# Will this change to a Trainium2 kernel pass its check?

The kernel runs 3 model parts in a row (stable3, qwenmoe, mobilellm) on the 8 cores of one Trainium2 chip. It is written with Tile and Bass and kept as a source tree under src/, which a build step joins into one file. The check builds it, runs it in the instruction-level simulator with the race detector on, and compares the outputs with a reference. The source before the change passes.

## The change

~~~diff
--- a/src/common/arena.py
+++ b/src/common/arena.py
@@ -3,13 +3,13 @@
 from src.common.kit import BF16, F32
 FIXED = {
     "tab32": ([128, WIDTH], F32), "tab16": ([128, WIDTH], BF16), "place": ([128, 4, 96], BF16), "minus_half": ([128, 12], F32),
-    "gain2": ([128, 16], F32), "gates": ([128, 4, 96], F32), "ga": ([128, 2], F32), "gm": ([128, 2], F32), "turn": ([128, 128], BF16),
+    "gain2": ([128, 16], F32), "gates": ([128, 4, 96], F32), "ga": ([128, 2], F32), "gm": ([128, 2], F32), "turn": ([128, 2, 2, 64], BF16),
     "stat": ([128, 64], F32),
     "x_all": ([96, 2560], BF16), "hid1": ([128, 7, 96], BF16), "y0": ([128, 512], BF16), "hid2": ([128, 12, 96], BF16),
     "y0_0": ([96, 512], BF16), "y0_1": ([96, 512], BF16), "y0_2": ([96, 512], BF16), "y0_3": ([96, 512], BF16), "part_o": ([96, 512], BF16),
     "got2": ([96, 896], BF16), "gots": ([96, 4, 144], BF16), "y1r": ([48, 2, 144], BF16), "got_o": ([96, 512], BF16), "y1b": ([64, 448], BF16), "y0r": ([32, 512], BF16),
     "qkv_tail": ([16, 1920], BF16), "xt": ([128, 2, 48], BF16), "xm": ([128, 2, 48], F32), "xg": ([128, 2, 48], BF16), "sq3": ([128, 2, 48], F32),
-    "p": ([128, 193], F32), "pb": ([128, 193], BF16), "pt": ([96, 2, 128], BF16), "dg": ([128, 120], BF16), "pn": ([6, 120], BF16),
+    "p": ([128, 194], F32), "pb": ([128, 4, 2, 48], BF16), "pt": ([96, 4, 128], BF16), "dg": ([128, 120], BF16), "pn": ([6, 120], BF16),
     "mt": ([64, 18, 6], BF16), "x2": ([128, 2, 48], F32), "sq4": ([128, 2, 48], F32),
     "pay": ([128, 2, 48], BF16), "ss_row": ([1, 48], F32), "rdiag": ([48, 48], F32), "r4": ([128, 48], F32), "gate4": ([128, 144], F32), "up4": ([128, 144], F32),
     "silu4": ([128, 144], F32), "hid4": ([128, 3, 48], BF16), "y2": ([48, 144], BF16),
@@ -20,7 +20,7 @@
 ZONES = {
     "low": {
         "z1": (0, [96, 2560], BF16), "ht1": (5120, [128, 20, 96], BF16), "silu1": (8960, [128, 672], F32), "part1": (11648, [96, 2048], BF16),
-        "kt": (0, [128, 18, 194], BF16), "sparse": (7008, [128, 18 * 38], BF16), "pq": (11840, [112, 962], BF16),
+        "kt": (0, [128, 36, 97], BF16), "even": (7008, [128, 36 * 32], BF16), "odd": (9312, [128, 36 * 32], BF16), "pq": (11840, [112, 962], BF16),
     },
     "high": {
         "turn_parts": (1408, [128, 2, 128], F32), "place32": (4480, [128, 4, 96], F32),
--- a/src/common/consts.py
+++ b/src/common/consts.py
@@ -1,5 +1,5 @@
 import numpy as np
-MAIN = {"ident": 128, "fold12": 32, "own6": 6}
+MAIN = {"ident": 128, "fold12": 32, "own6": 6, "parity": 2}
 SMALL = {"fold6": 32, "rows18": 128}
 MADE = {"ones": 128, "eighth": 96, "twice48": 48}
 AT, WIDTH = {}, 0
@@ -16,6 +16,7 @@
         "ident": p == q,
         "fold12": (p // 48 * 6 + p % 6 == q) & (p < 96),
         "own6": scored(p, q),
+        "parity": p % 32 // 3 % 2 == q,
         "fold6": p % 6 == q % 32,
         "rows18": scored(q, p % 6),
     }
--- a/src/common/vectors.py
+++ b/src/common/vectors.py
@@ -22,7 +22,7 @@
     nc, mem, pool = kit.nc, kit.mem, kit.lines["pool"]
     for ap in (kit.c32["ones"], kit.c16["ones"]):
         pool.inc(nc.gpsimd.memset(ap, 1.0))
-    for name in ("ga", "gm"):
+    for name in ("ga", "gm", "turn"):
         pool.inc(nc.gpsimd.memset(mem[name][:], 0.0))
     pool.wait(nc.gpsimd, pool.inc(nc.gpsimd.memset(mem["place32"][:], 0.0)))
     core = nc.gpsimd.partition_id()
@@ -60,7 +60,10 @@
             nc.vector.tensor_copy(out=mem[("ga", "gm")[c // 2]][:n, c % 2:c % 2 + 1], in_=bank[TURN][:n, 64 + c:65 + c])
         nc.vector.tensor_copy(out=mem["gain2"][:].rearrange("p (c j) -> p c j", j=4), in_=bank[TURN][:, 80:96].rearrange("p (j c) -> p c j", j=4))
         dve.wait(nc.vector, made)
-        dve.inc(nc.vector.tensor_tensor(out=mem["turn"][:], in0=parts[:, 0], in1=parts[:, 1], op=ALU.add))
+        for g in range(2):
+            own = slice(64 * g, 64 * g + 64)
+            twice = [parts[own, k, own].rearrange("p (o f) -> p o f", o=1).broadcast_to([64, 2, 64]) for k in range(2)]
+            dve.inc(nc.vector.tensor_tensor(out=mem["turn"][own, g], in0=twice[0], in1=twice[1], op=ALU.add))
         pe.wait(nc.scalar, third)
         act.inc(nc.scalar.copy(out=mem["gates"][:, 0:3, :].rearrange("p e t -> p (e t)"), in_=bank[GATES][:, 0:288]))
         lines["place"].wait(nc.scalar, lines["place"].total)
--- a/src/mobilellm/attend.py
+++ b/src/mobilellm/attend.py
@@ -1,30 +1,30 @@
 from src.common.evacuate import deal, ends
 from src.common.lines import section
 from src.mobilellm import queries, softmax
-from src.mobilellm.config import E, FLIP, MIX, PAIRS, PN, ROT, SCORES, SEQ, SS, V, row_of
+from src.mobilellm.config import E, FLIPS, MIX, PN, ROT, SCORES, SEQ, SLOTS, SS, V, row_of
 def mix(kit, shown):
     nc, mem, stream = kit.nc, kit.mem, kit.stream
     v = stream.wait(nc.tensor, "mo_v0")
-    shown[0][0].wait(nc.tensor, shown[0][1])
     ps = mem.bank[MIX]
-    for i in range(PAIRS):
-        for g in range(2):
-            for s in range(2):
-                nc.tensor.matmul(ps[64 * g:64 * g + 64, 3 * i:3 * i + 3], lhsT=v[:, 2 * i + g, E * s:E * s + E],
-                                 rhs=mem["pt"][:, s, row_of(i) + 3 * g:row_of(i) + 3 * g + 3], start=i == 0 and s == 0, stop=False,
-                                 skip_group_check=True, tile_position=(0, 64 * g))
-    shown[1][0].wait(nc.tensor, shown[1][1])
-    pn = mem["pn"][:, 0:108].rearrange("c (b g h) -> c g b h", b=SEQ, g=6)
-    cols = ps[:, 0:54].rearrange("p (b m h) -> p m b h", b=SEQ, m=3)
+    for x in range(SLOTS):
+        if x % 2 == 0:
+            shown[x // 2][0].wait(nc.tensor, shown[x // 2][1])
+        for c, m, d in ((c, m, d) for c in range(3) for m in range(3) for d in range(2)):
+            i, at = 3 * (2 * c + d) + m, 18 * c + 6 * m
+            nc.tensor.matmul(ps[64 * d:64 * d + 64, at:at + 6], lhsT=v[:, i, E * x:E * x + E], rhs=mem["pt"][:, x, row_of(i):row_of(i) + 6],
+                             start=x == at == 0, stop=False, skip_group_check=True, tile_position=(0, 64 * d))
+    shown[2][0].wait(nc.tensor, shown[2][1])
+    pn = mem["pn"][:, 0:108].rearrange("q (c d n h) -> q d n c h", c=3, d=2, n=6)
+    cols = ps[:, 0:54].rearrange("p (c n h) -> p n c h", c=3, n=6)
     for n in range(6):
-        m, g = divmod(n, 2)
-        mm = nc.tensor.matmul(cols[64 * g:64 * g + 64, m], lhsT=mem["v_new"][:SEQ, E * n:E * n + E], rhs=pn[:, n], start=False, stop=n >= 4,
-                              skip_group_check=True, tile_position=(0, 64 * g))
+        for d in range(2):
+            mm = nc.tensor.matmul(cols[64 * d:64 * d + 64, n], lhsT=mem["v_new"][:SEQ, E * n:E * n + E], rhs=pn[:, d, n], start=False, stop=n == 5,
+                                  skip_group_check=True, tile_position=(0, 64 * d))
     stream.free(mm, "mo_v0")
-    cols = ps[:, 0:54].rearrange("p (b m h) -> p m h b", b=SEQ, m=3)
-    heads = mem["mt"][:].rearrange("p (m g h) b -> p m g h b", m=3, g=2)
+    cols = ps[:, 0:54].rearrange("p (c k) -> p k c", c=3)
+    heads = mem["mt"][:].rearrange("p k (c d) -> p d k c", c=3)
     done = (kit.lines["freed"], stream.count_of("mo_v0"))
-    return deal(kit, [(*done, heads[:, :, g], cols[64 * g:64 * g + 64]) for g in range(2)])
+    return deal(kit, [(*done, heads[:, d], cols[64 * d:64 * d + 64]) for d in range(2)])
 def run(kit):
     mem = kit.mem
     with section(kit, "mo_attend") as sec:
@@ -33,8 +33,8 @@
         queries.values(kit, tokens_rooted)
         kit.fill.take(5)
         shown = softmax.turn(kit, *softmax.probabilities(kit, scored, rooted))
-        names = ("gq", "stat", "v_new", "qt", "turn", "sparse", "kt", "p", "pb", "pt", "dg", "pn", "mt", "tab16", "tab32", "minus_half")
+        names = ("gq", "stat", "v_new", "qt", "turn", "even", "odd", "kt", "p", "pb", "pt", "dg", "pn", "mt", "tab16", "tab32", "minus_half")
         mixed = mix(kit, shown)
         kit.fill.ends(sec)
-        ends(sec, mixed, *(mem[t] for t in names), *(mem.bank[b] for b in {V, SS, FLIP, ROT, SCORES, MIX, PN}))
+        ends(sec, mixed, *(mem[t] for t in names), *(mem.bank[b] for b in {V, SS, *FLIPS, ROT, SCORES, MIX, PN}))
 
--- a/src/mobilellm/config.py
+++ b/src/mobilellm/config.py
@@ -4,7 +4,8 @@
 HEADS_ALL = GROUPS * HEADS
 PAIRS = SEQ * GROUPS // 2
 BAND = 5
-PITCH = 38
+PITCH = 32
+SLOTS = 4
 KEYS = 193
 NEW = 96
 TILES = 9
@@ -21,6 +22,7 @@
 KEY_FLIP = ((0, 1), (3, 4))
 KEY_PARTS = (10, 8)
 V, SS, FLIP, ROT, SCORES, MIX, PN = 1, 2, 4, 7, 0, 2, 1
+FLIPS = (4, 3)
 def both(ap):
     return ap[:, 0:128].rearrange("p (i t) -> p i t", i=2)[:, :, 0:48]
 def loads_project(ins):
@@ -32,12 +34,12 @@
         at += width
     return out
 def loads_past(ins, name):
-    src, out, first = ins[f"mobilellm_{name}_past"].rearrange("b g (p h) e -> p (b g) (h e)", h=2), [], 0
+    src, out, first = ins[f"mobilellm_{name}_past"][:, :, :, :].flatten().rearrange("(i p f) -> p i f", p=96, f=SLOTS * E), [], 0
     for n, pairs in enumerate(KEY_PARTS if name == "k" else (PAIRS,)):
-        step, rows = (pairs, 2 * pairs) if name == "k" else (pairs // 2, 2 * pairs)
-        out.append(Load(f"mo_{name}{n}", [96, rows, 128], lambda t, first=first, step=step, rows=rows:
-                        [(t[:, i:i + step], src[:, first + i:first + i + step]) for i in range(0, rows, step)]))
-        first += rows
+        step = pairs // 2
+        out.append(Load(f"mo_{name}{n}", [96, pairs, SLOTS * E], lambda t, first=first, step=step, pairs=pairs:
+                        [(t[:, i:i + step], src[:, first + i:first + i + step]) for i in range(0, pairs, step)]))
+        first += pairs
     return out
 def loads_out(ins):
     src = ins["mobilellm_w_o"].rearrange("(k p) n -> p k n", p=E)
--- a/src/mobilellm/keys.py
+++ b/src/mobilellm/keys.py
@@ -12,18 +12,17 @@
             m = min(BANK, count - first)
             ps = mem.bank[KEY_FLIP[part][n]][:].bitcast(BF16)
             for i in range(first, first + m):
-                for half in range(2):
-                    at = 192 * (i - first) + 96 * half
-                    for g in range(2):
-                        op = nc.tensor.transpose(ps[64 * g:64 * g + 64, at:at + 96], raw[:, 2 * i + g, E * half:E * half + E],
-                                                 kit.c16["ident"][:96, 0:96], tile_position=(0, 64 * g))
+                for t in range(2):
+                    at = 192 * (i - first) + 96 * t
+                    op = nc.tensor.transpose(ps[:, at:at + 96], raw[:, i, 2 * E * t:2 * E * t + 2 * E], kit.c16["ident"][:96, 0:96])
             if first + m == count:
                 stream.free(op, load)
                 done = (kit.lines["freed"], stream.count_of(load))
             else:
                 done = (pe, pe.inc(op))
-            src = ps[:, 0:192 * m].rearrange("p (i h s) -> p i h s", i=m, h=2)
-            dst = mem["kt"][:, begin + first:begin + first + m, 0:2 * (NEW + 1)].rearrange("p i (h s) -> p i h s", h=2)[:, :, :, 0:NEW]
-            shown += deal(kit, [(*done, dst, src)], ("dve", "act")[n])
+            src = ps[:, 0:192 * m].rearrange("p (i t g s) -> p g i t s", i=m, t=2, g=2)
+            at = slice(begin + first, begin + first + m)
+            dst = mem["kt"][:].rearrange("p (i g) c -> p g i c", g=2)[:, :, at, 0:NEW].rearrange("p g i (t s) -> p g i t s", t=2)
+            shown += deal(kit, [(*done, dst[:, g], src[:, g]) for g in range(2)], ("dve", "act")[n])
         ends(sec, shown, mem["kt"], mem["tab16"], *(mem.bank[b] for b in KEY_FLIP[part]))
 
--- a/src/mobilellm/queries.py
+++ b/src/mobilellm/queries.py
@@ -36,16 +36,20 @@
 def rotate(kit, turned):
     nc, mem, pe, dve = kit.nc, kit.mem, kit.lines["pe"], kit.lines["dve"]
     dve.wait(nc.tensor, turned)
-    rotated = pe.inc(nc.tensor.matmul(mem.bank[ROT][:, 0:72], lhsT=mem["turn"][:], rhs=mem["qt"][:].rearrange("p j c b -> p (j c b)"),
-                                      start=True, stop=True))
+    for g in range(2):
+        mm = nc.tensor.matmul(mem.bank[ROT][:, 72 * g:72 * g + 72], lhsT=mem["turn"][:, g].rearrange("p d e -> p (d e)"),
+                              rhs=mem["qt"][:].rearrange("p j c b -> p (j c b)"), start=True, stop=True)
+    rotated = pe.inc(mm)
     summed = sums(kit)
-    rot = mem.bank[ROT][:, 0:72].rearrange("p (j c b) -> p j c b", j=3, c=4)
+    rot = mem.bank[ROT][:, 0:144].rearrange("p (g m c b) -> p g m c b", g=2, m=3, c=4)
     shown = []
-    for g, name in enumerate(("dve", "act")):
-        rows = slice(64 * g, 64 * g + 64)
-        sparse = mem["sparse"][rows].rearrange("p (b m w) -> p b m w", b=SEQ, m=3)[:, :, :, 3 * g:3 * g + 3]
-        new = mem["kt"][rows].rearrange("p (b m) s -> p b m s", b=SEQ)[:, :, :, NEW]
-        shown += deal(kit, [(pe, rotated, sparse, rot[rows, :, 0:3, :].rearrange("p h m b -> p b m h")),
-                            (pe, rotated, new, rot[rows, :, 3, :].rearrange("p m b -> p b m"))], name)
+    for half, (name, buffer) in enumerate((("dve", "even"), ("act", "odd"))):
+        rows = slice(64 * half, 64 * half + 64)
+        sparse = mem[buffer][rows].rearrange("p (b m g w) -> p g b m w", b=SEQ, m=3, g=2)
+        jobs = [(pe, rotated, sparse[:, g, :, :, 0:3], rot[rows, g, :, 0:3, :].rearrange("p m h b -> p b m h")) for g in range(2)]
+        if half == 0:
+            new = mem["kt"][rows].rearrange("p (b m g) s -> p g b m s", b=SEQ, m=3)[:, :, :, :, NEW]
+            jobs.append((pe, rotated, new, rot[rows, :, :, 3, :].rearrange("p g m b -> p g b m")))
+        shown += deal(kit, jobs, name)
     return shown, *scales(kit, summed)
 
--- a/src/mobilellm/softmax.py
+++ b/src/mobilellm/softmax.py
@@ -1,16 +1,18 @@
 from src.common.evacuate import deal
 from src.common.flip import flip
 from src.common.kit import ACT, ALU, AX
-from src.mobilellm.config import BAND, FLIP, KEYS, NEW, PAIRS, PITCH, PN, ROT, SCORES, SEQ
+from src.mobilellm.config import BAND, FLIPS, KEYS, NEW, PAIRS, PITCH, PN, SCORES, SEQ
 def scores(kit, ready):
     nc, mem = kit.nc, kit.mem
     for line, count in ready:
         line.wait(nc.tensor, count)
-    for r in range(BAND):
+    halves = (("even", 0, NEW + 1), ("odd", NEW + 1, NEW))
+    for r, g, half in ((r, g, half) for r in range(BAND) for g in range(2) for half in halves):
         for i in range(r, PAIRS, BAND):
-            a, first = i // BAND, PITCH * i - 6 * r
-            mm = nc.tensor.matmul(mem.bank[SCORES][32 * a:32 * a + 32, 0:KEYS], lhsT=mem["sparse"][:, first:first + 32], rhs=mem["kt"][:, i, 0:KEYS],
-                                  start=r == 0, stop=i + BAND >= PAIRS or r == BAND - 1, skip_group_check=True, tile_position=(0, 32 * a))
+            a, first, (name, at, width) = i // BAND, PITCH * (2 * i + g) - 6 * r - 3 * g, half
+            mm = nc.tensor.matmul(mem.bank[SCORES][32 * a:32 * a + 32, at:at + width], lhsT=mem[name][:, first:first + 32],
+                                  rhs=mem["kt"][:, 2 * i + g, 0:width], start=r == g == at, stop=g == 1 and (i + BAND >= PAIRS or r == BAND - 1),
+                                  skip_group_check=True, tile_position=(0, 32 * a))
     return kit.lines["pe"].inc(mm)
 def compact(ap):
     return ap.rearrange("p (a w) -> p a w", a=4)[:, :, 0:6 * BAND]
@@ -24,24 +26,32 @@
     dve.wait(nc.vector, dve.inc(nc.vector.reduce_max(out=st[:, 49:50], in_=sc[:, 0:KEYS], axis=AX.X)))
     low = dve.inc(nc.vector.tensor_scalar(out=st[:, 50:51], in0=st[:, 49:50], scalar1=st[:, 48:49], scalar2=-1.0, op0=ALU.mult, op1=ALU.mult))
     dve.wait(nc.scalar, low)
-    raised = act.inc(nc.scalar.activation(out=p[:], in_=sc[:, 0:KEYS], func=ACT.Exp, bias=st[:, 50:51], scale=st[:, 48:49],
+    raised = act.inc(nc.scalar.activation(out=p[:, 0:KEYS], in_=sc[:, 0:KEYS], func=ACT.Exp, bias=st[:, 50:51], scale=st[:, 48:49],
                                           accum_out=st[:, 51:52]))
     act.wait(nc.vector, raised)
     dve.wait(nc.vector, dve.inc(nc.vector.reciprocal(out=st[:, 52:53], in_=st[:, 51:52])))
-    scaled = dve.inc(nc.vector.tensor_scalar(out=mem["pb"][:], in0=p[:], scalar1=st[:, 52:53], scalar2=None, op0=ALU.mult))
+    shares = dve.inc(nc.vector.tensor_scalar(out=st[:, 53:55], in0=kit.c32["parity"], scalar1=st[:, 52:53], scalar2=None, op0=ALU.mult))
+    past = p[:].rearrange("p (s w) -> p s w", s=2)[:, :, 0:NEW].rearrange("p s (t q) -> p t s q", t=2)
+    own = mem["pb"][:].rearrange("p (t s) g q -> p g t s q", t=2)
+    dve.wait(nc.vector, shares)
+    dve.wait(nc.scalar, shares)
+    scaled = [(dve, dve.inc(nc.vector.tensor_scalar(out=own[:, 0], in0=past, scalar1=st[:, 53:54], scalar2=None, op0=ALU.mult))),
+              (act, act.inc(nc.scalar.activation(out=own[:, 1], in_=past, func=ACT.Copy, scale=st[:, 54:55])))]
     diag = dve.inc(nc.vector.tensor_scalar(out=mem["dg"][:].rearrange("p (a w) -> p a w", a=4), in0=compact(kit.c16["ident"]), scalar1=p[:, NEW:NEW + 1], scalar2=st[:, 52:53],
                                            op0=ALU.mult, op1=ALU.mult))
     return scaled, diag
 def turn(kit, scaled, diag):
     nc, mem, pe, dve = kit.nc, kit.mem, kit.lines["pe"], kit.lines["dve"]
-    dve.wait(nc.tensor, scaled)
-    op, ps = flip(kit, FLIP, [mem["pb"][:, (NEW + 1) * s:(NEW + 1) * s + 96] for s in range(2)], 128)
-    flipped = pe.inc(op)
+    for line, count in scaled:
+        line.wait(nc.tensor, count)
+    jobs = []
+    for n, b in enumerate(FLIPS):
+        op, ps = flip(kit, b, [mem["pb"][:, x].rearrange("p g q -> p (g q)") for x in (2 * n, 2 * n + 1)], 128)
+        jobs.append((pe, pe.inc(op), mem["pt"][:, 2 * n:2 * n + 2], ps[:96, 0:256].rearrange("p (s r) -> p s r", s=2)))
     dve.wait(nc.tensor, diag)
     spread = pe.inc(nc.tensor.matmul(mem.bank[PN][:SEQ, 0:120], lhsT=kit.c16["own6"], rhs=mem["dg"][:], start=True, stop=True))
     kit.fill.take(1)
-    shown = deal(kit, [(pe, flipped, mem["pt"][:], ps[:96, 0:256].rearrange("p (s r) -> p s r", s=2)),
-                       (pe, spread, mem["pn"][:], mem.bank[PN][:SEQ, 0:120])])
+    shown = deal(kit, [*jobs, (pe, spread, mem["pn"][:], mem.bank[PN][:SEQ, 0:120])])
     nc.scalar.preload_act_table(ACT.Silu)
     return shown
 
--- a/src/qwenmoe/layer.py
+++ b/src/qwenmoe/layer.py
@@ -2,12 +2,14 @@
 from src.common.evacuate import ends
 from src.common.lines import section
 from src.common.warm import warm
+from src.mobilellm.config import NEW
 from src.qwenmoe import down, experts, scale, tokens
 from src.qwenmoe.config import DOWN_A, DOWN_B, EXPERTS, ROWS, UP
 def run(kit, upto):
     nc, mem, lines, dve = kit.nc, kit.mem, kit.lines, kit.lines["dve"]
     with section(kit, "qwenmoe") as sec:
-        sec.ends(lines["pool"], lines["pool"].inc(nc.gpsimd.memset(mem["sparse"][:], 0.0)), mem["sparse"])
+        for name, ap in (("even", mem["even"][:]), ("odd", mem["odd"][:]), ("kt", mem["kt"][:, :, NEW])):
+            sec.ends(lines["pool"], lines["pool"].inc(nc.gpsimd.memset(ap, 0.0)), mem[name])
         kit.stream.issue(upto)
         down.seed_a(kit, 0)
         warm(kit, DOWN_B[1], 28)
--- a/src/stable3/layer.py
+++ b/src/stable3/layer.py
@@ -37,6 +37,6 @@
         for name in ("rows", "gates_in", "qkv_tail"):
             sec.ends(lines["small"], lines["small"].total, mem[name])
         sec.ends(lines["place"], lines["place"].total, mem["place32"])
-        for name in ("tab16", "tab32", "place32", "ga", "gm"):
+        for name in ("tab16", "tab32", "place32", "ga", "gm", "turn"):
             sec.ends(pool, pool.total, mem[name])
 
~~~

## Review

The change moves the mobilellm keys, scores and value mix to a new layout. This look opens the arena: where do kt, even, odd, pq and their neighbours lie, and how are addresses assigned?

~~~text
$ cat -n src/common/arena.py | sed -n '1,80p'
1	from contextlib import ExitStack
2	from src.common.consts import WIDTH
3	from src.common.kit import BF16, F32
4	FIXED = {
5	    "tab32": ([128, WIDTH], F32), "tab16": ([128, WIDTH], BF16), "place": ([128, 4, 96], BF16), "minus_half": ([128, 12], F32),
6	    "gain2": ([128, 16], F32), "gates": ([128, 4, 96], F32), "ga": ([128, 2], F32), "gm": ([128, 2], F32), "turn": ([128, 128], BF16),
7	    "stat": ([128, 64], F32),
8	    "x_all": ([96, 2560], BF16), "hid1": ([128, 7, 96], BF16), "y0": ([128, 512], BF16), "hid2": ([128, 12, 96], BF16),
9	    "y0_0": ([96, 512], BF16), "y0_1": ([96, 512], BF16), "y0_2": ([96, 512], BF16), "y0_3": ([96, 512], BF16), "part_o": ([96, 512], BF16),
10	    "got2": ([96, 896], BF16), "gots": ([96, 4, 144], BF16), "y1r": ([48, 2, 144], BF16), "got_o": ([96, 512], BF16), "y1b": ([64, 448], BF16), "y0r": ([32, 512], BF16),
11	    "qkv_tail": ([16, 1920], BF16), "xt": ([128, 2, 48], BF16), "xm": ([128, 2, 48], F32), "xg": ([128, 2, 48], BF16), "sq3": ([128, 2, 48], F32),
12	    "p": ([128, 193], F32), "pb": ([128, 193], BF16), "pt": ([96, 2, 128], BF16), "dg": ([128, 120], BF16), "pn": ([6, 120], BF16),
13	    "mt": ([64, 18, 6], BF16), "x2": ([128, 2, 48], F32), "sq4": ([128, 2, 48], F32),
14	    "pay": ([128, 2, 48], BF16), "ss_row": ([1, 48], F32), "rdiag": ([48, 48], F32), "r4": ([128, 48], F32), "gate4": ([128, 144], F32), "up4": ([128, 144], F32),
15	    "silu4": ([128, 144], F32), "hid4": ([128, 3, 48], BF16), "y2": ([48, 144], BF16),
16	    "gotf": ([96, 4, 144], BF16), "gq": ([48, 1922], BF16), "mt_all": ([64, 8, 108], BF16), "ss_all": ([8, 48], F32), "h4a": ([128, 8, 48], BF16),
17	    "h4b": ([128, 48], BF16), "got4": ([96, 4, 144], BF16),
18	    "out0b": ([96, 512], BF16), "out1": ([96, 1152], BF16), "out1b": ([96, 896], BF16), "out2": ([48, 1152], BF16),
19	}
20	ZONES = {
21	    "low": {
22	        "z1": (0, [96, 2560], BF16), "ht1": (5120, [128, 20, 96], BF16), "silu1": (8960, [128, 672], F32), "part1": (11648, [96, 2048], BF16),
23	        "kt": (0, [128, 18, 194], BF16), "sparse": (7008, [128, 18 * 38], BF16), "pq": (11840, [112, 962], BF16),
24	    },
25	    "high": {
26	        "turn_parts": (1408, [128, 2, 128], F32), "place32": (4480, [128, 4, 96], F32),
27	        "silu2": (0, [128, 2, 288], F32), "tmp2": (2304, [128, 288], F32), "gs2": (3456, [128, 288], F32), "rdiag2": (4608, [96, 96], F32),
28	    },
29	    "rows": {
30	        "vec_in": (0, [10, 512], BF16), "rows": (2560, [4, 864], BF16), "gates_in": (4288, [96, 3], BF16), "vec1f": (4320, [128, 2, 20], F32),
31	        "v_new": (768, [32, 384], BF16), "qt": (1536, [128, 3, 4, 6], BF16),
32	    },
33	    "parts": {
34	        "got1": (0, [96, 2048], BF16), "sq2": (0, [96, 2048], BF16),
35	        "part_a0": (0, [112, 576], BF16), "part_a1": (1152, [112, 576], BF16), "part_b": (2304, [96, 896], BF16),
36	    },
37	    "tokens": {"ht2": (0, [128, 16, 96], BF16), "part4": (768, [112, 576], BF16)},
38	}
39	RING = 118 * 1024
40	def size_of(shape, dtype):
41	    n = 4 if dtype == F32 else 2
42	    for d in shape[1:]:
43	        n *= d
44	    return -(-n // 32) * 32
45	class Arena:
46	    def __init__(self, nc):
47	        self.nc, self.stack, self.t = nc, ExitStack(), {}
48	        self.start = -(-nc.sbuf_base // 32) * 32
49	        at = 0
50	        for name, (shape, dtype) in FIXED.items():
51	            self.put(name, shape, dtype, at)
52	            at += size_of(shape, dtype)
53	        for uses in ZONES.values():
54	            for name, (offset, shape, dtype) in uses.items():
55	                self.put(name, shape, dtype, at + offset)
56	            at += max(offset + size_of(shape, dtype) for offset, shape, dtype in uses.values())
57	        self.ring_at = at
58	        self.total = at + RING
59	        self.fence = self.stack.enter_context(nc.sbuf_tensor("arena", [128, self.total // 2], BF16))
60	        self.bank = [self.stack.enter_context(nc.psum_tensor(f"bank{i}", [128, 512], F32)) for i in range(8)]
61	    def put(self, name, shape, dtype, at):
62	        self.t[name] = self.nc.alloc_sbuf_tensor_at(name, shape, dtype, offset=self.start + at)
63	        return self.t[name]
64	    def __getitem__(self, name):
65	        return self.t[name]
~~~

The arena places kt at low offset 0 (18 x 194 x 2 = 6984 bytes, unchanged), even at 7008, odd at 9312 to 11616, inside silu1 (8960 to 11648) and below pq at 11840. The hazards are odd over silu1, the kt memset over z1, the turn memset against its vector write, and bank 3. Where does vectors.py order the memsets?

~~~text
$ cat -n src/common/vectors.py | sed -n '1,80p'
1	from src.common.consts import MAIN_W, SMALL_W
2	from src.common.kit import ALU, ds
3	from src.common.lines import section
4	from src.mobilellm.config import pieces_project
5	TURN, GATES = 1, 2
6	GAINS = ((0, 128), (128, 16), (144, 128), (272, 16))
7	def load(kit):
8	    nc, ins, mem, small = kit.nc, kit.ins, kit.mem, kit.lines["small"]
9	    rows = mem["rows"]
10	    for dst, src in (
11	        (mem["tab32"][:48, MAIN_W:MAIN_W + SMALL_W], kit.tables[1][:, :]),
12	        (rows[0:4, 0:512], ins["qwenmoe_g_m"].rearrange("(c f) -> c f", c=4)),
13	        (rows[0:1, 512:656], ins["mobilellm_g_a"].rearrange("(o f) -> o f", o=1)),
14	        (rows[0:1, 656:800], ins["mobilellm_g_m"].rearrange("(o f) -> o f", o=1)),
15	        (rows[0:1, 800:832], ins["mobilellm_cos"][:, :]),
16	        (rows[0:1, 832:864], ins["mobilellm_sin"][:, :]),
17	        (mem["gates_in"][:], ins["qwenmoe_gates"][:, :]),
18	        *pieces_project(ins, mem["qkv_tail"], 1),
19	    ):
20	        small.inc(nc.scalar.dma_start(out=dst, in_=src), 16)
21	def made(kit):
22	    nc, mem, pool = kit.nc, kit.mem, kit.lines["pool"]
23	    for ap in (kit.c32["ones"], kit.c16["ones"]):
24	        pool.inc(nc.gpsimd.memset(ap, 1.0))
25	    for name in ("ga", "gm"):
26	        pool.inc(nc.gpsimd.memset(mem[name][:], 0.0))
27	    pool.wait(nc.gpsimd, pool.inc(nc.gpsimd.memset(mem["place32"][:], 0.0)))
28	    core = nc.gpsimd.partition_id()
29	    for n in range(4):
30	        op = nc.gpsimd.dma_start(out=mem["place32"][32 * n:32 * n + 12, n, :], in_=kit.tables[2][:, ds(42 - core * 6, 96)])
31	        kit.lines["place"].inc(op, 16)
32	def spread(kit):
33	    nc, mem, lines = kit.nc, kit.mem, kit.lines
34	    pe, act, dve, pool = (lines[n] for n in ("pe", "act", "dve", "pool"))
35	    rows, c16, c32, bank = mem["rows"], kit.c16, kit.c32, mem.bank
36	    with section(kit, "vectors") as sec:
37	        lines["small"].wait(nc.tensor, lines["small"].total)
38	        for j in range(4):
39	            nc.tensor.matmul(bank[TURN][:, 80 + 4 * j:84 + 4 * j], lhsT=rows[0:4, j:512:4], rhs=c16["ident"][0:4, 0:4], start=True, stop=True)
40	        one = c16["ident"][0:1, 0:1]
41	        for c, (at, n) in enumerate(GAINS):
42	            nc.tensor.matmul(bank[TURN][:n, 64 + c:65 + c], lhsT=rows[0:1, 512 + at:512 + at + n], rhs=one, start=True, stop=True)
43	        second = pe.inc(nc.tensor.matmul(bank[TURN][:, 0:64], lhsT=c16["ones"][0:1, :], rhs=rows[0:1, 800:864], start=True, stop=True))
44	        for e in range(3):
45	            mm = nc.tensor.matmul(bank[GATES][:, 96 * e:96 * e + 96], lhsT=mem["gates_in"][:, e:e + 1].broadcast_to([96, 128]),
46	                                  rhs=c16["ident"][:96, 0:96], start=True, stop=True)
47	        third = pe.inc(mm)
48	        pe.wait(nc.vector, second)
49	        parts, ident = mem["turn_parts"], kit.c32["ident"]
50	        cos, sin = (bank[TURN][:, 32 * k:32 * k + 32].rearrange("p (o f) -> p o f", o=1) for k in range(2))
51	        nc.vector.tensor_tensor(out=parts[:, 0].rearrange("p (n f) -> p n f", n=4), in0=ident.rearrange("p (n f) -> p n f", n=4),
52	                                in1=cos.broadcast_to([128, 4, 32]), op=ALU.mult)
53	        views = [t.rearrange("p (a h f) -> p h a f", a=2, h=2) for t in (parts[:, 1], ident)]
54	        for h, sign in ((0, -1.0), (1, 1.0)):
55	            made = nc.vector.scalar_tensor_tensor(out=views[0][:, h], in0=views[1][:, 1 - h], scalar=sign, in1=sin.broadcast_to([128, 2, 32]),
56	                                                  op0=ALU.mult, op1=ALU.mult)
57	        nc.vector.tensor_tensor(out=c16["twice48"][:96, :], in0=c16["ident"][:96, 0:48], in1=c16["ident"][:96, 48:96], op=ALU.add)
58	        made = dve.inc(made)
59	        for c, (at, n) in enumerate(GAINS):
60	            nc.vector.tensor_copy(out=mem[("ga", "gm")[c // 2]][:n, c % 2:c % 2 + 1], in_=bank[TURN][:n, 64 + c:65 + c])
61	        nc.vector.tensor_copy(out=mem["gain2"][:].rearrange("p (c j) -> p c j", j=4), in_=bank[TURN][:, 80:96].rearrange("p (j c) -> p c j", j=4))
62	        dve.wait(nc.vector, made)
63	        dve.inc(nc.vector.tensor_tensor(out=mem["turn"][:], in0=parts[:, 0], in1=parts[:, 1], op=ALU.add))
64	        pe.wait(nc.scalar, third)
65	        act.inc(nc.scalar.copy(out=mem["gates"][:, 0:3, :].rearrange("p e t -> p (e t)"), in_=bank[GATES][:, 0:288]))
66	        lines["place"].wait(nc.scalar, lines["place"].total)
67	        act.inc(nc.scalar.copy(out=mem["place"][:], in_=mem["place32"][:]))
68	        for line in (act, dve):
69	            for name in ("rows", "gates_in", "gain2", "turn", "turn_parts", "ga", "gm", "gates", "place", "place32", "tab16", "tab32"):
70	                sec.ends(line, line.total, mem[name])
71	            for b in (TURN, GATES):
72	                sec.ends(line, line.total, bank[b])
~~~

This look opens the mobilellm queries: who writes qt, who uses bank ROT and which columns do the sums take?

~~~text
$ cat -n src/mobilellm/queries.py | sed -n '1,60p'
1	from src.common.evacuate import deal
2	from src.common.kit import ACT, ALU, F32
3	from src.common.rms import inv_root
4	from src.mobilellm.config import FLIP, NEW, PQ_AT, ROT, SEQ, SS, SUMS, V
5	def add(kit):
6	    nc, mem, pe = kit.nc, kit.mem, kit.lines["pe"]
7	    gq, sel, ps = mem["gq"], kit.c16["fold6"][:48, 0:SEQ], mem.bank[FLIP]
8	    nc.scalar.preload_act_table(ACT.Exp)
9	    for j in range(3):
10	        for c, at in enumerate(PQ_AT[:4]):
11	            n = 4 * j + c
12	            mm = nc.tensor.matmul(ps[:, SEQ * n:SEQ * n + SEQ], lhsT=gq[:, at + 128 * j:at + 128 * j + 128], rhs=sel, start=n == 0, stop=True, skip_group_check=True)
13	    [(_, turned)] = deal(kit, [(pe, pe.inc(mm), mem["qt"][:].rearrange("p j c b -> p (j c b)"), ps[:, 0:12 * SEQ])])
14	    return turned
15	def sums(kit):
16	    mem, squares = kit.mem, kit.mem["gq"][:, SUMS:SUMS + 2].bitcast(F32)
17	    kit.nc.tensor.matmul(mem.bank[SS][:, 1:2], lhsT=kit.c32["rows18"][:48, :], rhs=squares, start=True, stop=True)
18	    return kit.lines["pe"].inc(kit.nc.tensor.matmul(mem.bank[SS][:32, 0:1], lhsT=kit.c32["fold6"][:48, 0:32], rhs=squares, start=False, stop=True,
19	                                                    skip_group_check=True))
20	def values(kit, rooted):
21	    nc, mem, pe = kit.nc, kit.mem, kit.lines["pe"]
22	    for i, at in enumerate(PQ_AT[4:]):
23	        mm = nc.tensor.matmul(mem.bank[V][0:32, 192 * i:192 * i + 192], lhsT=kit.c16["fold6"][:48, 0:32], rhs=mem["gq"][:, at:at + 192],
24	                              start=i == 0, stop=True, skip_group_check=True)
25	    pe.wait(nc.scalar, pe.inc(mm))
26	    kit.lines["pool"].wait(nc.scalar, rooted)
27	    kit.lines["act"].inc(nc.scalar.activation(out=mem["v_new"][:], in_=mem.bank[V][0:32, 0:384], func=ACT.Copy, scale=mem["stat"][0:32, 46:47]))
28	def scales(kit, summed):
29	    nc, mem, st, dve, pool = kit.nc, kit.mem, kit.mem["stat"], kit.lines["dve"], kit.lines["pool"]
30	    kit.lines["pe"].wait(nc.vector, summed)
31	    for i, n in enumerate((1, 64)):
32	        var = dve.inc(nc.vector.tensor_scalar(out=st[:, 44 + i:45 + i], in0=mem.bank[SS][:, 1:2], scalar1=n / 1152, scalar2=n * 1e-6, op0=ALU.mult, op1=ALU.add))
33	    dve.wait(nc.gpsimd, var)
34	    rows = pool.inc(nc.gpsimd.tensor_tensor(out=st[:, 47:49], in0=st[:, 44:46], in1=mem["minus_half"][:, 0:2], op=ALU.pow))
35	    return rows, inv_root(kit, st[:32, 46:47], mem.bank[SS][:32, 0:1], st[:32, 43:44], 1152)
36	def rotate(kit, turned):
37	    nc, mem, pe, dve = kit.nc, kit.mem, kit.lines["pe"], kit.lines["dve"]
38	    dve.wait(nc.tensor, turned)
39	    rotated = pe.inc(nc.tensor.matmul(mem.bank[ROT][:, 0:72], lhsT=mem["turn"][:], rhs=mem["qt"][:].rearrange("p j c b -> p (j c b)"),
40	                                      start=True, stop=True))
41	    summed = sums(kit)
42	    rot = mem.bank[ROT][:, 0:72].rearrange("p (j c b) -> p j c b", j=3, c=4)
43	    shown = []
44	    for g, name in enumerate(("dve", "act")):
45	        rows = slice(64 * g, 64 * g + 64)
46	        sparse = mem["sparse"][rows].rearrange("p (b m w) -> p b m w", b=SEQ, m=3)[:, :, :, 3 * g:3 * g + 3]
47	        new = mem["kt"][rows].rearrange("p (b m) s -> p b m s", b=SEQ)[:, :, :, NEW]
48	        shown += deal(kit, [(pe, rotated, sparse, rot[rows, :, 0:3, :].rearrange("p h m b -> p b m h")),
49	                            (pe, rotated, new, rot[rows, :, 3, :].rearrange("p m b -> p b m"))], name)
50	    return shown, *scales(kit, summed)
~~~

The vectors section writes turn on the vector engine after a pool memset issued elsewhere. This look opens the section lines: how does a section make a new tile or bank wait for the former owner of its bytes?

~~~text
$ cat -n src/common/lines.py | sed -n '1,80p'
1	from contextlib import contextmanager
2	class Line:
3	    def __init__(self, tc, name):
4	        self.sem = tc.alloc_semaphore(name)
5	        self.name = name
6	        self.total = 0
7	        self.entry = 0
8	    def inc(self, inst, n=1):
9	        inst.then_inc(self.sem, n)
10	        self.total += n
11	        return self.total
12	    def wait(self, engine, count):
13	        engine.wait_ge(self.sem, max(0, count - self.entry))
14	class Section:
15	    def __init__(self):
16	        self.done = {}
17	    def ends(self, line, count, *tensors):
18	        self.done.setdefault((line.sem, count - line.entry), []).extend(t[:] for t in tensors)
19	@contextmanager
20	def section(kit, name):
21	    for line in kit.lines.values():
22	        line.entry = line.total
23	    kit.stream.begin()
24	    sec = Section()
25	    with kit.tc.tile_critical(name=name, done=sec.done):
26	        yield sec
27	        kit.stream.ends(sec)
28	        for line in kit.lines.values():
29	            if line.total > line.entry:
30	                sec.done.setdefault((line.sem, line.total - line.entry), [])
~~~

lines.py wraps each section in tile_critical and hands it the counts and tensors of sec.ends as done=. This look opens the stable3 layer, where the change adds turn to the tensors ended on the pool line: what lies in that section?

~~~text
$ cat -n src/stable3/layer.py | sed -n '1,60p'
1	from src.common import vectors
2	from src.common.consts import MAIN_W
3	from src.common.lines import section
4	from src.stable3 import down, gate_up, norm
5	from src.stable3.config import CHUNKS
6	def run(kit, upto):
7	    nc, mem, lines = kit.nc, kit.mem, kit.lines
8	    with section(kit, "stable3") as sec:
9	        kit.x_ready = lines["xin"].inc(nc.sync.dma_start(out=mem["x_all"][:], in_=kit.ins["stable3_x"][:, :]), 16)
10	        kit.stream.issue("st_gate0")
11	        lines["vin"].inc(nc.sync.dma_start(out=mem["tab32"][:, 0:MAIN_W], in_=kit.tables[0][:, :]), 16)
12	        for i, name in enumerate(("stable3_g_m", "stable3_b_m")):
13	            src = kit.ins[name].rearrange("(c f) -> c f", c=CHUNKS)
14	            lines["vin"].inc(nc.scalar.dma_start(out=mem["vec_in"][CHUNKS * i:CHUNKS * i + CHUNKS, :], in_=src), 16)
15	        pool = lines["pool"]
16	        pool.wait(nc.gpsimd, pool.inc(nc.gpsimd.memset(mem["minus_half"][:], -0.5)))
17	        kit.stream.issue("st_down4")
18	        vectors.load(kit)
19	        std = norm.stats(kit)
20	        vectors.made(kit)
21	        for name in ("out0b", "out1", "out1b", "out2"):
22	            sec.ends(pool, pool.inc(nc.gpsimd.memset(mem[name][:], 0.0)), mem[name])
23	        vec = norm.gains(kit)
24	        ready = norm.features(kit, std, vec)
25	        up_done = gate_up.matmuls(kit, ready)
26	        down.seed(kit)
27	        hid = gate_up.hidden(kit, up_done)
28	        done = down.matmuls(kit, hid)
29	        down.store(kit, done)
30	        norm.small_tables(kit)
31	        kit.stream.issue(upto)
32	        for line in (lines["act"], lines["dve"]):
33	            for name in ("x_all", "stat", "z1", "ht1", "silu1", "hid1", "part1", "tab16", "tab32", "vec_in", "vec1f", "minus_half"):
34	                sec.ends(line, line.total, mem[name])
35	            for b in range(8):
36	                sec.ends(line, line.total, mem.bank[b])
37	        for name in ("rows", "gates_in", "qkv_tail"):
38	            sec.ends(lines["small"], lines["small"].total, mem[name])
39	        sec.ends(lines["place"], lines["place"].total, mem["place32"])
40	        for name in ("tab16", "tab32", "place32", "ga", "gm"):
41	            sec.ends(pool, pool.total, mem[name])
~~~

The queries file shows values on bank V and sums on bank SS, neither on ROT. This look opens the mobilellm configuration: what do row_of, the loads and the bank numbers say about the key and value layout?

~~~text
$ cat -n src/mobilellm/config.py | sed -n '1,60p'
1	from src.common.stream import Load
2	D, MINE = 1152, 144
3	SEQ, GROUPS, HEADS, E = 6, 6, 3, 64
4	HEADS_ALL = GROUPS * HEADS
5	PAIRS = SEQ * GROUPS // 2
6	BAND = 5
7	PITCH = 38
8	KEYS = 193
9	NEW = 96
10	TILES = 9
11	def row_of(i):
12	    return 32 * (i // BAND) + 6 * (i % BAND)
13	HID = 3
14	ROWS_MINE = [(0, 128), (128, 16)]
15	PROJECT = (0, 1, 2)
16	UPPER = 64
17	SUMS = 960
18	LOWER = 962
19	PQ_AT = (0, LOWER, 384, LOWER + 384, 768, LOWER + 768)
20	XT, SQ = 3, 3
21	KEY_FLIP = ((0, 1), (3, 4))
22	KEY_PARTS = (10, 8)
23	V, SS, FLIP, ROT, SCORES, MIX, PN = 1, 2, 4, 7, 0, 2, 1
24	def both(ap):
25	    return ap[:, 0:128].rearrange("p (i t) -> p i t", i=2)[:, :, 0:48]
26	def loads_project(ins):
27	    return [Load("mo_qkv", [128, 1920], lambda t: pieces_project(ins, t, 0))]
28	def pieces_project(ins, t, i):
29	    (first, rows), out, at = ROWS_MINE[i], [], 0
30	    for name, width in (("q", D), ("k", 384), ("v", 384)):
31	        out.append((t[:rows, at:at + width], ins[f"mobilellm_w_{name}"][first:first + rows, :]))
32	        at += width
33	    return out
34	def loads_past(ins, name):
35	    src, out, first = ins[f"mobilellm_{name}_past"].rearrange("b g (p h) e -> p (b g) (h e)", h=2), [], 0
36	    for n, pairs in enumerate(KEY_PARTS if name == "k" else (PAIRS,)):
37	        step, rows = (pairs, 2 * pairs) if name == "k" else (pairs // 2, 2 * pairs)
38	        out.append(Load(f"mo_{name}{n}", [96, rows, 128], lambda t, first=first, step=step, rows=rows:
39	                        [(t[:, i:i + step], src[:, first + i:first + i + step]) for i in range(0, rows, step)]))
40	        first += rows
41	    return out
42	def loads_out(ins):
43	    src = ins["mobilellm_w_o"].rearrange("(k p) n -> p k n", p=E)
44	    return [Load("mo_o", [E, 2 * TILES, MINE], lambda t: [(t[:], src)])]
45	def loads_mlp(ins):
46	    out = []
47	    for name in ("gate", "up"):
48	        w = ins[f"mobilellm_w_{name}"].rearrange("(r f) n -> r f n", f=MINE)
49	        main, rest = w[:, 0:128].rearrange("r p n -> p r n"), w[:, 128:MINE]
50	        out.append(Load(f"mo_{name}", [128, TILES, 384], lambda t, main=main, rest=rest: [(t[:, 0:8, :], main), (t[:, 8, :], rest)]))
51	    wd = ins["mobilellm_w_down"].rearrange("(k p) n -> p k n", p=128)
52	    return out + [Load("mo_down", [128, HID, D], lambda t: [(t[:], wd)])]
~~~

The configuration shows the last flip was on bank 4 alone and the change adds bank 3, also a key flip bank; the fill object issues work inside mo_attend. Which banks do the warm-ups and DOWN groups in src/ take?

~~~text
$ grep -rnE 'fill|DOWN_[AB]|^(UP|GATE|[A-Z_, ]+) = |def warm|warm\(' src
src/qwenmoe/down.py:3:from src.qwenmoe.config import B, DOWN_A, DOWN_B, EXPERTS, HID
src/qwenmoe/down.py:12:    mem, banks = kit.mem, DOWN_A[half]
src/qwenmoe/down.py:26:            mm = beside(kit, spot(kit, DOWN_A[half], b, g), g, mem["hid2"][:HID[m], 3 * e + m, 48 * half:48 * half + 48], rows, False, stop)
src/qwenmoe/down.py:42:    for bank, (first, width) in zip(DOWN_B, B):
src/qwenmoe/tokens.py:4:PAIR, AHEAD = 2, 3
src/qwenmoe/experts.py:5:PARTS = ((128, 0, 192), (96, 192, 288))
src/qwenmoe/config.py:2:D, F = 2048, 352
src/qwenmoe/config.py:3:EXPERTS = 4
src/qwenmoe/config.py:4:J = 4
src/qwenmoe/config.py:5:TILES = 16
src/qwenmoe/config.py:6:SHORT = 12
src/qwenmoe/config.py:7:CHUNKS = TILES // J
src/qwenmoe/config.py:8:HID = [128, 128, 96]
src/qwenmoe/config.py:9:FOLD = (0, 1)
src/qwenmoe/config.py:10:TURNS = (2, 3, 6, 7)
src/qwenmoe/config.py:11:SCALE = 7
src/qwenmoe/config.py:12:GATE, UP = (0, 2), (1, 3)
src/qwenmoe/config.py:13:HALVES = 2
src/qwenmoe/config.py:14:STEP = CHUNKS // HALVES
src/qwenmoe/config.py:15:A = 1152
src/qwenmoe/config.py:16:B = [(1152, 448), (1600, 448)]
src/qwenmoe/config.py:17:DOWN_A, DOWN_B = ((4, 5), (6, 7)), (5, 6)
src/qwenmoe/config.py:18:ROWS = ("y0_0", "y0_1", "y0_2", "y0_3")
src/qwenmoe/layer.py:6:from src.qwenmoe.config import DOWN_A, DOWN_B, EXPERTS, ROWS, UP
src/qwenmoe/layer.py:13:        warm(kit, DOWN_B[1], 28)
src/qwenmoe/layer.py:14:        warm(kit, UP[0], 2)
src/qwenmoe/layer.py:27:        shown = halves.store(kit, DOWN_A[0], done, mem["part_a0"])
src/qwenmoe/layer.py:35:        shown = halves.store(kit, DOWN_A[1], done, mem["part_a1"])
src/qwenmoe/layer.py:36:        ends(sec, shown, mem["hid2"], mem["part_a1"], *(mem.bank[b] for b in DOWN_A[1]))
src/qwenmoe/fill.py:5:from src.qwenmoe.config import A, B, DOWN_B, EXPERTS, HID
src/qwenmoe/fill.py:7:ORDER = ("qw_down_b0", "qw_down_b1", "qw_down_b2", "qw_down_b3", "st_rest")
src/qwenmoe/fill.py:11:        banks = [f"bank{b}" for b in DOWN_B]
src/qwenmoe/fill.py:27:        [mm] = along(kit, [kit.mem.bank[DOWN_B[i]][:96, 0:width]], kit.mem["hid2"][:HID[m], 3 * e + m, :],
src/qwenmoe/fill.py:49:            jobs = [(*self.done[i], mem["part_b"][:, a - A:a - A + width], mem.bank[b][:96, 0:width]) for i, ((a, width), b) in enumerate(zip(B, DOWN_B))]
src/qwenmoe/fill.py:50:            banks, shown = DOWN_B, deal(self.kit, jobs, "act dve")
src/qwenmoe/fill.py:55:    def warm(self, bank, count):
src/qwenmoe/fill.py:56:        at = (self.kit.lines["pe"], self.kit.lines["pe"].inc(warm(self.kit, bank, count)))
src/stable3/config.py:2:D, F = 2560, 864
src/stable3/config.py:3:CHUNKS, J = 5, 4
src/stable3/config.py:4:TILES = CHUNKS * J
(119 lines in all)
~~~

queries.py line 48 reads bank ROT as head j, group pair c ("p h m b"), while the change names the same two axes "p m h b". How does src/mobilellm order the query columns when it fills pq?

~~~text
$ grep -rnE '"pq"|HEADS|rearrange\(.*(h|g|m)|PQ_AT|LOWER' src/mobilellm
src/mobilellm/queries.py:4:from src.mobilellm.config import FLIP, NEW, PQ_AT, ROT, SEQ, SS, SUMS, V
src/mobilellm/queries.py:10:        for c, at in enumerate(PQ_AT[:4]):
src/mobilellm/queries.py:22:    for i, at in enumerate(PQ_AT[4:]):
src/mobilellm/queries.py:46:        sparse = mem["sparse"][rows].rearrange("p (b m w) -> p b m w", b=SEQ, m=3)[:, :, :, 3 * g:3 * g + 3]
src/mobilellm/queries.py:47:        new = mem["kt"][rows].rearrange("p (b m) s -> p b m s", b=SEQ)[:, :, :, NEW]
src/mobilellm/queries.py:48:        shown += deal(kit, [(pe, rotated, sparse, rot[rows, :, 0:3, :].rearrange("p h m b -> p b m h")),
src/mobilellm/queries.py:49:                            (pe, rotated, new, rot[rows, :, 3, :].rearrange("p m b -> p b m"))], name)
src/mobilellm/config.py:3:SEQ, GROUPS, HEADS, E = 6, 6, 3, 64
src/mobilellm/config.py:4:HEADS_ALL = GROUPS * HEADS
src/mobilellm/config.py:18:LOWER = 962
src/mobilellm/config.py:19:PQ_AT = (0, LOWER, 384, LOWER + 384, 768, LOWER + 768)
src/mobilellm/config.py:35:    src, out, first = ins[f"mobilellm_{name}_past"].rearrange("b g (p h) e -> p (b g) (h e)", h=2), [], 0
src/mobilellm/mlp.py:37:    scaled = [times(kit, mem[f"{name}4"][:].rearrange("p (m t) -> p m t", m=HID), mem.bank[b][:, 0:144].rearrange("p (m t) -> p m t", m=HID), r3,
src/mobilellm/mlp.py:40:    return times(kit, mem["hid4"][:].rearrange("p m t -> p (m t)"), mem["silu4"][:], mem["up4"][:], (act, silued), (dve, scaled[1]))
src/mobilellm/project.py:37:                    rhs = rhs.rearrange("p (g h e) -> p h g e", g=2, h=3)
src/mobilellm/project.py:48:    pq = mem["pq"]
src/mobilellm/project.py:57:        ends(sec, shown, *(mem[t] for t in ("gotf", "xg", "sq3", "pq", "ga", "qkv_tail", "tab16", "tab32")),
src/mobilellm/attend.py:17:    pn = mem["pn"][:, 0:108].rearrange("c (b g h) -> c g b h", b=SEQ, g=6)
src/mobilellm/attend.py:18:    cols = ps[:, 0:54].rearrange("p (b m h) -> p m b h", b=SEQ, m=3)
src/mobilellm/attend.py:24:    cols = ps[:, 0:54].rearrange("p (b m h) -> p m h b", b=SEQ, m=3)
src/mobilellm/attend.py:25:    heads = mem["mt"][:].rearrange("p (m g h) b -> p m g h b", m=3, g=2)
src/mobilellm/softmax.py:32:    diag = dve.inc(nc.vector.tensor_scalar(out=mem["dg"][:].rearrange("p (a w) -> p a w", a=4), in0=compact(kit.c16["ident"]), scalar1=p[:, NEW:NEW + 1], scalar2=st[:, 52:53],
src/mobilellm/out.py:3:from src.mobilellm.config import HEADS_ALL, ROWS_MINE, SEQ, both
src/mobilellm/out.py:13:            for k in range(HEADS_ALL):
src/mobilellm/out.py:15:                                      start=k == 0, stop=k == HEADS_ALL - 1)
src/mobilellm/keys.py:25:            src = ps[:, 0:192 * m].rearrange("p (i h s) -> p i h s", i=m, h=2)
src/mobilellm/keys.py:26:            dst = mem["kt"][:, begin + first:begin + first + m, 0:2 * (NEW + 1)].rearrange("p i (h s) -> p i h s", h=2)[:, :, :, 0:NEW]
~~~

This look opens the projection section that produces pq: does it place the query columns of one chunk as (head, group of the pair, element) or otherwise?

~~~text
$ cat -n src/mobilellm/project.py | sed -n '1,70p'
1	from src.common.evacuate import deal, ends
2	from src.common.kit import ALU, F32
3	from src.common.lines import section
4	from src.common.products import along
5	from src.mobilellm.config import D, PROJECT, ROWS_MINE, SQ, SUMS, UPPER, XT, both
6	def added(kit):
7	    mem, mm = kit.mem, None
8	    for i, (first, rows) in enumerate(ROWS_MINE):
9	        for r in range(4):
10	            mm = kit.nc.tensor.matmul(mem.bank[XT][:rows, 64 * i:64 * i + 48], lhsT=mem["gotf"][:, r, first:first + rows],
11	                                      rhs=kit.c16["twice48"][:96, :], start=r == 0, stop=r == 3)
12	    return mm
13	def features(kit):
14	    nc, mem, pe, dve = kit.nc, kit.mem, kit.lines["pe"], kit.lines["dve"]
15	    xg, sq, xt = mem["xg"], mem["sq3"], mem["xt"]
16	    sums = both(mem.bank[XT])
17	    pe.wait(nc.vector, pe.inc(added(kit)))
18	    gain = mem["ga"][:].rearrange("p (i o) -> p i o", o=1).broadcast_to([128, 2, 48])
19	    scaled = dve.inc(nc.vector.tensor_tensor(out=xg[:], in0=sums, in1=gain, op=ALU.mult))
20	    dve.wait(nc.vector, dve.inc(nc.vector.tensor_copy(out=xt[:], in_=sums)))
21	    return scaled, dve.inc(nc.vector.tensor_tensor(out=sq[:], in0=xt[:], in1=xt[:], op=ALU.mult))
22	def residual(kit):
23	    gain = kit.mem["gm"][:].rearrange("p (i o) -> p i o", o=1).broadcast_to([128, 2, 48])
24	    kit.lines["dve"].inc(kit.nc.vector.tensor_tensor(out=kit.mem["xm"][:], in0=kit.mem["xt"][:], in1=gain, op=ALU.mult))
25	def products(kit, scaled, squared):
26	    nc, mem, pe, dve, stream = kit.nc, kit.mem, kit.lines["pe"], kit.lines["dve"], kit.stream
27	    w = [stream.wait(nc.tensor, "mo_qkv"), mem["qkv_tail"]]
28	    dve.wait(nc.tensor, scaled)
29	    done = []
30	    for c, b in enumerate(PROJECT):
31	        for i, (first, rows) in enumerate(ROWS_MINE):
32	            width = 384 if c < 2 else 192
33	            for g in range(2):
34	                at = 768 * c + width * g
35	                rhs = w[i][:rows, at:at + width]
36	                if at < D:
37	                    rhs = rhs.rearrange("p (g h e) -> p h g e", g=2, h=3)
38	                mm = nc.tensor.matmul(mem.bank[b][UPPER * g:UPPER * g + 48, 0:width], lhsT=mem["xg"][:rows, i, :], rhs=rhs, start=i == 0, stop=i == 1,
39	                                      skip_group_check=True, tile_position=(0, UPPER * g))
40	        done.append((pe, pe.inc(mm)) if c < 2 else (kit.lines["freed"], stream.count_of("mo_qkv")))
41	    stream.free(mm, "mo_qkv")
42	    dve.wait(nc.tensor, squared)
43	    for i, (first, rows) in enumerate(ROWS_MINE):
44	        mms = along(kit, [mem.bank[SQ][:48, 0:1]], mem["sq3"][:rows, i, :], [kit.c32["ones"][:rows, 0:1]], i == 0, i == 1)
45	    return done, (pe, pe.inc(mms[-1]))
46	def run(kit, upto):
47	    mem = kit.mem
48	    pq = mem["pq"]
49	    with section(kit, "mo_project") as sec:
50	        scaled, squared = features(kit)
51	        done, sums = products(kit, scaled, squared)
52	        jobs = [(*at, pq[:, 384 * c:384 * c + width], mem.bank[b][:112, 0:width]) for c, (at, b, width) in enumerate(zip(done, PROJECT, (384, 384, 192)))]
53	        shown = deal(kit, [*jobs[:2], jobs[2], (*sums, pq[:48, SUMS:SUMS + 2].bitcast(F32), mem.bank[SQ][:48, 0:1])])
54	        kit.stream.issue(upto, hold=shown)
55	        residual(kit)
56	        sec.ends(kit.lines["dve"], kit.lines["dve"].total, mem["xm"], mem["xt"], mem["gm"])
57	        ends(sec, shown, *(mem[t] for t in ("gotf", "xg", "sq3", "pq", "ga", "qkv_tail", "tab16", "tab32")),
58	             *(mem.bank[b] for b in (*PROJECT, XT)))
~~~

project.py line 37 orders each 384-column query chunk as (h g e), one chunk per group pair, so axis j is the head and axis c below 3 the pair; the change reads them swapped. The fill object writes banks during mo_attend. This look opens it: do its qw_down_b products touch bank 3, which the new flip takes?

~~~text
$ cat -n src/qwenmoe/fill.py | sed -n '1,70p'
1	from src.common.evacuate import deal
2	from src.common.products import along
3	from src.common.warm import warm
4	from src.qwenmoe import down
5	from src.qwenmoe.config import A, B, DOWN_B, EXPERTS, HID
6	from src.stable3 import rest as stable3_rest
7	ORDER = ("qw_down_b0", "qw_down_b1", "qw_down_b2", "qw_down_b3", "st_rest")
8	class Fill:
9	    def __init__(self, kit):
10	        self.kit, self.steps, self.done, self.shown, self.touched = kit, [], {}, None, {}
11	        banks = [f"bank{b}" for b in DOWN_B]
12	        for what in ORDER:
13	            if what == "qw_down_b1":
14	                self.steps.append((("place", "y0", *banks), None, lambda: down.seed(kit)))
15	            if what == "st_rest":
16	                for i in range(8):
17	                    names = (f"bank{stable3_rest.BANK}", *(("hid1",) if i else ("x_all", "tab16")))
18	                    self.steps.append((names, what if i == 7 else None, lambda i=i: stable3_rest.step(kit, i)))
19	                continue
20	            e, blocks = int(what[-1]), range(len(B))
21	            order = [(m, i) for i in blocks for m in range(3)] if e == EXPERTS - 1 else [(m, i) for m in range(3) for i in blocks]
22	            for n, (m, i) in enumerate(order):
23	                self.steps.append((("hid2", banks[i]), what if n == len(order) - 1 else None, lambda e=e, m=m, i=i: self.product(e, m, i)))
24	    def product(self, e, m, i):
25	        kit, (first, width) = self.kit, B[i]
26	        w = kit.stream.wait(kit.nc.tensor, f"qw_down_b{e}")
27	        [mm] = along(kit, [kit.mem.bank[DOWN_B[i]][:96, 0:width]], kit.mem["hid2"][:HID[m], 3 * e + m, :],
28	                     [w[:HID[m], m, first - A:first - A + width]], e == m == 0, e == EXPERTS - 1 and m == 2)
29	        if e == EXPERTS - 1 and m == 2 and i == 0:
30	            self.done[0] = self.counted = (kit.lines["pe"], kit.lines["pe"].inc(mm))
31	        return mm
32	    def take(self, count):
33	        kit, names = self.kit, set()
34	        for touched, freed, step in self.steps[:count]:
35	            self.counted = None
36	            mm = step()
37	            names |= {*touched}
38	            if freed:
39	                kit.stream.free(mm, freed)
40	                done = {f"qw_down_b{EXPERTS - 1}": 1, "st_rest": 2}.get(freed)
41	                self.done[done] = (kit.lines["freed"], kit.stream.count_of(freed))
42	        steps, self.steps = self.steps[:count], self.steps[count:]
43	        if steps:
44	            self.shown = (kit.lines["freed"], kit.stream.count_of(freed)) if freed else self.counted or (kit.lines["pe"], kit.lines["pe"].inc(mm))
45	            self.touched |= dict.fromkeys(names, self.shown)
46	    def store(self, what):
47	        mem = self.kit.mem
48	        if what == "b":
49	            jobs = [(*self.done[i], mem["part_b"][:, a - A:a - A + width], mem.bank[b][:96, 0:width]) for i, ((a, width), b) in enumerate(zip(B, DOWN_B))]
50	            banks, shown = DOWN_B, deal(self.kit, jobs, "act dve")
51	        else:
52	            banks, shown = (stable3_rest.BANK,), deal(self.kit, [(*self.done[2], mem["part_o"][:], mem.bank[stable3_rest.BANK][:96, :])], "act")
53	        for b, at in zip(banks, shown):
54	            self.touched[f"bank{b}", at[0]] = self.touched[f"part_{what}", at[0]] = at
55	    def warm(self, bank, count):
56	        at = (self.kit.lines["pe"], self.kit.lines["pe"].inc(warm(self.kit, bank, count)))
57	        self.touched |= dict.fromkeys((f"bank{bank}", "x_all", "tab16"), at)
58	    def ends(self, sec):
59	        for name, (line, count) in self.touched.items():
60	            name = name[0] if isinstance(name, tuple) else name
61	            sec.ends(line, count, self.kit.mem.bank[int(name[4:])] if name.startswith("bank") else self.kit.mem[name])
62	        self.touched = {}
~~~

fill.py lines 11 and 22 to 28 put the qw_down_b products on banks 5 and 6 (DOWN_B), so bank 3 is not theirs. This look opens attend.py in full: in what order does run issue the rotation, the scores, the values and the fills, and what does the tensor engine wait for?

~~~text
$ cat -n src/mobilellm/attend.py | sed -n '1,40p'
1	from src.common.evacuate import deal, ends
2	from src.common.lines import section
3	from src.mobilellm import queries, softmax
4	from src.mobilellm.config import E, FLIP, MIX, PAIRS, PN, ROT, SCORES, SEQ, SS, V, row_of
5	def mix(kit, shown):
6	    nc, mem, stream = kit.nc, kit.mem, kit.stream
7	    v = stream.wait(nc.tensor, "mo_v0")
8	    shown[0][0].wait(nc.tensor, shown[0][1])
9	    ps = mem.bank[MIX]
10	    for i in range(PAIRS):
11	        for g in range(2):
12	            for s in range(2):
13	                nc.tensor.matmul(ps[64 * g:64 * g + 64, 3 * i:3 * i + 3], lhsT=v[:, 2 * i + g, E * s:E * s + E],
14	                                 rhs=mem["pt"][:, s, row_of(i) + 3 * g:row_of(i) + 3 * g + 3], start=i == 0 and s == 0, stop=False,
15	                                 skip_group_check=True, tile_position=(0, 64 * g))
16	    shown[1][0].wait(nc.tensor, shown[1][1])
17	    pn = mem["pn"][:, 0:108].rearrange("c (b g h) -> c g b h", b=SEQ, g=6)
18	    cols = ps[:, 0:54].rearrange("p (b m h) -> p m b h", b=SEQ, m=3)
19	    for n in range(6):
20	        m, g = divmod(n, 2)
21	        mm = nc.tensor.matmul(cols[64 * g:64 * g + 64, m], lhsT=mem["v_new"][:SEQ, E * n:E * n + E], rhs=pn[:, n], start=False, stop=n >= 4,
22	                              skip_group_check=True, tile_position=(0, 64 * g))
23	    stream.free(mm, "mo_v0")
24	    cols = ps[:, 0:54].rearrange("p (b m h) -> p m h b", b=SEQ, m=3)
25	    heads = mem["mt"][:].rearrange("p (m g h) b -> p m g h b", m=3, g=2)
26	    done = (kit.lines["freed"], stream.count_of("mo_v0"))
27	    return deal(kit, [(*done, heads[:, :, g], cols[64 * g:64 * g + 64]) for g in range(2)])
28	def run(kit):
29	    mem = kit.mem
30	    with section(kit, "mo_attend") as sec:
31	        ready, rooted, tokens_rooted = queries.rotate(kit, queries.add(kit))
32	        scored = softmax.scores(kit, ready)
33	        queries.values(kit, tokens_rooted)
34	        kit.fill.take(5)
35	        shown = softmax.turn(kit, *softmax.probabilities(kit, scored, rooted))
36	        names = ("gq", "stat", "v_new", "qt", "turn", "sparse", "kt", "p", "pb", "pt", "dg", "pn", "mt", "tab16", "tab32", "minus_half")
37	        mixed = mix(kit, shown)
38	        kit.fill.ends(sec)
39	        ends(sec, mixed, *(mem[t] for t in names), *(mem.bank[b] for b in {V, SS, FLIP, ROT, SCORES, MIX, PN}))
~~~

attend.py confirms the order rotate, scores, values, turn, mix. Does the swapped head and pair axis make the outputs differ from the reference?

## Verdict

1. The change splits scores by key parity (even, odd), rotates per group with a zero-padded turn, flips into banks 4 and 3, and merges both groups in one value matmul.
2. Memory: kt 0 to 6984, even 7008 to 9312, odd 9312 to 11616, then pq 11840 (arena.py line 23). z1, ht1, silu1 end in stable3/layer.py lines 32 to 34.
3. Memset to vector write of turn: stable3 ends it on pool, vectors writes it in the next section; tile_critical likely orders it. The same goes for the kt memset.
4. Banks and waits: the qw_down_b products of the fill go to banks 5 and 6 (DOWN_B), so bank 3 is not theirs. The shown counts match the three reads in mix. Probabilities wait on shares; tensor waits on both scaled counts.
5. Layouts: 4p+x gives group p//48, matching parity, pb, pt, and values; b = 2c+d matches pn and mt.
6. Decisive: project.py line 37 orders each query chunk (h g e); queries.py lines 9 to 13 put 128-column block j (head) first and chunk c (pair) second. Old line 48 reads "p h m b". The new line reads "p m h b", so pair m, head h receives the query of pair h, head m. Both axes are 3, so nothing is refused. Off-diagonal heads attend with the wrong query: wrong values.

Forecast: wrong values.

## The check

~~~text
tile_stack_stable3_qwenmoe_mobilellm.py: 41 modules, 1526 lines
Relative error of output 0 in the simulator: 3.066e-03
Relative error of output 1 in the simulator: 4.716e-03
Relative error of output 2 in the simulator: 3.902e-01
E   AssertionError: relative error 3.902482e-01 > 2e-2 in output 2
E   assert 0.390248214837521 < 0.02
1 failed
~~~

## Finding the cause

The run completed and only the comparison failed: output 2 has relative error 3.902e-01 against 2e-2, while outputs 0 and 1 are close, as the verdict foresaw. Does restoring the axis order of the rotated queries bring output 2 under the limit, or is a second layout error left?

The assertion names no race or read error. In src/mobilellm/project.py line 37 each 384-column query chunk of one group pair is ordered (h g e). queries.add takes 128-column block j and chunk c from it, so in qt, and in bank ROT, axis j is the head and axis c below 3 is the pair. The old line 48 of queries.py read these axes as "p h m b". The change's line for jobs in rotate reads "p m h b", so the slot for pair m and head h in even and odd receives the query of pair h and head m. Six of the nine (pair, head) combinations score the wrong keys. Both axes have length 3, so the build accepts it.

~~~diff
--- a/src/mobilellm/queries.py
+++ b/src/mobilellm/queries.py
@@ -46,7 +46,7 @@
     for half, (name, buffer) in enumerate((("dve", "even"), ("act", "odd"))):
         rows = slice(64 * half, 64 * half + 64)
         sparse = mem[buffer][rows].rearrange("p (b m g w) -> p g b m w", b=SEQ, m=3, g=2)
-        jobs = [(pe, rotated, sparse[:, g, :, :, 0:3], rot[rows, g, :, 0:3, :].rearrange("p m h b -> p b m h")) for g in range(2)]
+        jobs = [(pe, rotated, sparse[:, g, :, :, 0:3], rot[rows, g, :, 0:3, :].rearrange("p h m b -> p b m h")) for g in range(2)]
         if half == 0:
             new = mem["kt"][rows].rearrange("p (b m g) s -> p g b m s", b=SEQ, m=3)[:, :, :, :, NEW]
             jobs.append((pe, rotated, new, rot[rows, :, :, 3, :].rearrange("p g m b -> p g b m")))
~~~

The kernel likely passes: output 2 should fall well below 2e-2, to the order of the errors of outputs 0 and 1, and those two should stay at 3.066e-03 and 4.716e-03. No memory order changes with this edit.

~~~text
tile_stack_stable3_qwenmoe_mobilellm.py: 41 modules, 1526 lines
Relative error of output 0 in the simulator: 3.066e-03
Relative error of output 1 in the simulator: 4.716e-03
Relative error of output 2 in the simulator: 6.191e-03
1 passed
~~~

## Why

In src/mobilellm/project.py, line 37 orders each query chunk as (h g e), and queries.add lays the blocks out in qt by j, then chunk c. In bank ROT, axis j is therefore the head and axis c below 3 the group pair. The change's rotate, in src/mobilellm/queries.py, named those axes "p m h b" when filling even and odd, so pair m, head h received the query of pair h, head m. That run ended with relative error 3.902e-01 in output 2. Changing only that string to "p h m b" gave 6.191e-03 and a pass, with outputs 0 and 1 unchanged, which isolates the axis order as the cause. With head and pair axes both of length 3, reading ROT as head, then pair, held; the swapped names ran but gave wrong values.

Read before the verdict: src/common/arena.py:1-80, src/common/vectors.py:1-80, src/mobilellm/queries.py:1-60, src/common/lines.py:1-80, src/stable3/layer.py:1-60, src/mobilellm/config.py:1-60, src/mobilellm/project.py:1-70, src/qwenmoe/fill.py:1-70, src/mobilellm/attend.py:1-40.
